# Will this change to a Trainium2 kernel pass its check?

The kernel runs 3 model parts in a row (bitnet, griffin, tinyllama) on the 8 cores of one Trainium2 chip. It is written with Tile and Bass and kept as a source tree under src/, which a build step joins into one file. The check builds it, runs it in the instruction-level simulator with the race detector on, and compares the outputs with a reference. The source before the change passes.

## The change

~~~diff
--- a/src/bitnet/attend.py
+++ b/src/bitnet/attend.py
@@ -3,7 +3,7 @@
 from src.bitnet.rope import rotate, turn_tables, values
 from src.common.arena import narrow
 from src.common.lines import section
-from src.common.softmax import soften
+from src.common.softmax import divide, exps, peaks, soften
 OP = mybir.AluOpType
 SPANS = (0, 128, 384)
 TURNED = (0, 320, 512)
@@ -19,18 +19,20 @@
     n = f.pe.up(inst)
     s.finish(f.pe, n, *halves, m.hT, bank)
     return n
-def score(f, m, s, head, rotated):
+def score(f, m, s, head, rotated=0):
     nc, q = f.nc, (m.q0, m.q1)[head % 2]
-    nc.tensor.wait_ge(f.dve.sem, rotated)
+    if rotated:
+        nc.tensor.wait_ge(f.dve.sem, rotated)
     for (t0, n), out in zip(TILES, score_rows(f, head)):
         keys = t0 + n
         nc.tensor.matmul(out, lhsT=q[:, t0 : t0 + n], rhs=m.k[:, :keys], start=True, stop=False)
         inst = nc.tensor.matmul(out[:, t0:keys], lhsT=f.consts.ident[:n, :n], rhs=f.consts.causal[:n, :n], start=False, stop=True)
     n = f.pe.up(inst)
     s.finish(f.pe, n, q, m.k, f.consts.ident, f.consts.causal, f.banks[2 * (head % 2)], f.banks[2 * (head % 2) + 1])
-def turn(f, m, s, head, soft):
+def turn(f, m, s, head, soft=0):
     nc, p, pT = f.nc, (m.p0, m.p1)[head % 2], (m.pT0, m.pT1)[head % 2]
-    nc.tensor.wait_ge(f.dve.sem, soft)
+    if soft:
+        nc.tensor.wait_ge(f.dve.sem, soft)
     view = narrow(f.banks[6], 576)
     for r, (r0, rn) in enumerate(TILES):
         for t in range(r, 3):
@@ -56,29 +58,44 @@
     nc.vector.wait_ge(f.pe.sem, n)
     n = f.dve.up(nc.vector.tensor_copy(out=out[:], in_=bank[:, :320]))
     s.finish(f.dve, n, out, bank)
+def bufs(m, head):
+    return ((m.swap0, m.t10, m.t20, m.q0), (m.swap1, m.t11, m.t21, m.q1))[head % 2]
+def softmax_of(f, m, head):
+    p, peak, total, inv = ((m.p0, m.peak0, m.sum0, m.inv0), (m.p1, m.peak1, m.sum1, m.inv1))[head % 2]
+    groups = [(n, 0, [(r, p[:n, at : at + r.shape[1]])]) for r, at, (_, n) in zip(score_rows(f, head), SPANS, TILES)]
+    return groups, peak, total, inv, [p, *f.banks[2 * (head % 2) : 2 * (head % 2) + 2]]
 def first(f, m, w, rides):
     with section(f, "bitnet_attend0") as s:
         made = turn_tables(f, m, s)
-        rotate(f, m, s, f.banks[3], m.swap1, m.t11, m.t21, m.k, tables=made, scale=SCALE)
+        rotate(f, m, s, f.banks[3], *bufs(m, 1)[:3], m.k, tables=made, scale=SCALE)
         ready = project(f, m, w, s, 0)
-        f.stream.issue(s, rides, after=(f.pe, ready))
+        f.stream.issue(s, rides)
         values(f, m, s)
-        rotated = rotate(f, m, s, f.banks[4], m.swap0, m.t10, m.t20, m.q0, ready=ready)
-        project(f, m, w, s, 1)
+        rotated = rotate(f, m, s, f.banks[4], *bufs(m, 0), ready=ready)
+        ready = project(f, m, w, s, 1)
         score(f, m, s, 0, rotated)
-def step(f, m, w, i, rides):
+        rotate(f, m, s, f.banks[5], *bufs(m, 1), ready=ready)
+def step(f, m, w, i):
     with section(f, f"bitnet_attend{i}") as s:
-        p, peak, total, inv = ((m.p0, m.peak0, m.sum0, m.inv0), (m.p1, m.peak1, m.sum1, m.inv1))[(i + 1) % 2]
-        if i < 3:
-            project(f, m, w, s, i + 1)
-        f.stream.issue(s, rides)
-        rows = [(n, 0, [(r, p[:n, at : at + r.shape[1]])]) for r, at, (_, n) in zip(score_rows(f, i - 1), SPANS, TILES)]
-        soft = soften(f, s, rows, peak, total, inv, [p, *f.banks[2 * ((i + 1) % 2) : 2 * ((i + 1) % 2) + 2]])
-        if i < 4:
-            bufs = ((m.swap0, m.t10, m.t20, m.q0), (m.swap1, m.t11, m.t21, m.q1))[i % 2]
-            rotated = rotate(f, m, s, f.banks[4 + i % 2], *bufs)
+        ready = project(f, m, w, s, i + 1)
+        soft = soften(f, s, *softmax_of(f, m, i - 1))
         turned = turn(f, m, s, i - 1, soft)
-        if i < 4:
-            score(f, m, s, i, rotated)
+        score(f, m, s, i)
+        rotate(f, m, s, f.banks[4 + (i + 1) % 2], *bufs(m, i + 1), ready=ready)
         mix(f, m, s, i - 1, turned)
+def last_softmaxes(f, m):
+    with section(f, "bitnet_attend3") as s:
+        score(f, m, s, 3)
+        scored = f.pe.at
+        two, three = softmax_of(f, m, 2), softmax_of(f, m, 3)
+        ready2 = peaks(f, s, two[0], two[1])
+        f.nc.vector.wait_ge(f.pe.sem, scored)
+        ready3 = peaks(f, s, three[0], three[1])
+        done2 = exps(f, s, two[0], ready2, two[1], two[2], two[4])
+        done3 = exps(f, s, three[0], ready3, three[1], three[2], three[4])
+        divide(f, s, two[0], done2, two[2], two[3], two[4])
+        divide(f, s, three[0], done3, three[2], three[3], three[4])
+def last_values(f, m, head):
+    with section(f, f"bitnet_attend_mix{head}") as s:
+        mix(f, m, s, head, turn(f, m, s, head))
 
--- a/src/bitnet/gate_up.py
+++ b/src/bitnet/gate_up.py
@@ -15,13 +15,13 @@
     for k in range(count):
         inst = f.nc.tensor.matmul(f.banks[j][:, :320], lhsT=stationary(t, k, j), rhs=z[:, k, :], start=first and k == 0, stop=last and k == count - 1)
     return inst
-def run(f, b, w, own, rides):
+def run(f, b, w, rides):
     nc = f.nc
     with section(f, "bitnet_gate") as s:
         for j in ORDER:
             inst = feed(f, b, w, j, 0, True, False)
             if j == ORDER[0]:
-                landed = f.stream.issue(s, own + rides, after=(f.pe, f.pe.up(inst)))[: len(own)]
+                f.stream.issue(s, rides, after=(f.pe, f.pe.up(inst)))
         c, total = f.consts, f.banks[7]
         parts = [(total[:, :320], c.ones32[:], (0, 320)), (total[:, :160], c.parity[:, 0, :], (320, 160)), (total[:, 160:320], c.parity[:, 1, :], (320, 160))]
         nc.scalar.wait_ge(f.pe.sem, spread(f, parts, b.stats))
@@ -30,9 +30,6 @@
         s.finish(f.pe, f.pe.at, b.stats, c.ones32, c.parity)
         nc.vector.wait_ge(f.act.sem, normed)
         for i, j in enumerate(ORDER):
-            if i < 2:
-                for line, count in landed[i::2]:
-                    nc.tensor.wait_ge(line.sem, count)
             feed(f, b, w, j, 1, False, False)
             ready = f.pe.up(feed(f, b, w, j, 2, False, True))
             if i % 2 or j == 6:
--- a/src/bitnet/lift.py
+++ b/src/bitnet/lift.py
@@ -29,13 +29,15 @@
         scale_tables(f, m)
         s.finish(f.pe, f.pe.at, *x, c.ident, w.wkv0, w.wkv1, f.banks[3], f.banks[6], m.hT)
         s.finish(f.act, f.act.at, m.junk, m.ss, m.rs, c.eps, *x)
-        s.finish(f.dve, f.dve.at, m.hT, m.ss, m.sum0, m.sum1, f.vectors.first_cols, *f.banks[:3])
+        s.finish(f.dve, f.dve.at, m.hT, f.vectors.first_cols, *f.banks[:3])
         s.finish(f.pool, f.pool.at, m.cs, m.css, m.rs)
+def clear(f, m):
+    with section(f, "bitnet_clear") as s:
+        for t in (m.ss, m.sum0, m.sum1):
+            f.dve.up(f.nc.vector.memset(t[:], 1.0))
+        s.finish(f.dve, f.dve.at, m.ss, m.sum0, m.sum1)
 def squares(f, m, x):
     nc = f.nc
-    f.dve.up(nc.vector.memset(m.sum0[:], 1.0))
-    f.dve.up(nc.vector.memset(m.sum1[:], 1.0))
-    nc.scalar.wait_ge(f.dve.sem, f.dve.up(nc.vector.memset(m.ss[:], 1.0)))
     for t, (_, n) in enumerate(TILES):
         if t:
             nc.scalar.wait_ge(f.act.sem, f.act.at)
--- a/src/common/ids.py
+++ b/src/common/ids.py
@@ -1,8 +1,8 @@
 class Ids:
     def __init__(self, nc):
         self.nc, self.kept = nc, {}
-    def read_all(self):
-        for engine in (self.nc.tensor, self.nc.vector, self.nc.scalar):
+    def read(self, *engines):
+        for engine in engines:
             self.pid(engine)
     def pid(self, engine):
         key = str(engine.engine)
--- a/src/common/softmax.py
+++ b/src/common/softmax.py
@@ -1,6 +1,6 @@
 from concourse import mybir
 ACT, OP, X = mybir.ActivationFunctionType, mybir.AluOpType, mybir.AxisListType.X
-def soften(f, s, groups, peak, total, inv, used, part=None):
+def peaks(f, s, groups, peak, part=None):
     nc, ready = f.nc, []
     for i, (n, scored, spans) in enumerate(groups):
         if scored:
@@ -14,24 +14,35 @@
         ready.append(at)
     if part is None:
         ready = [at] * len(groups)
+    return ready
+def exps(f, s, groups, ready, peak, total, used, part=None):
+    nc, done = f.nc, []
     for i, (n, _, spans) in enumerate(groups):
         nc.scalar.wait_ge(f.dve.sem, ready[i])
         for k, (score, p) in enumerate(spans):
             out = total[:n, i : i + 1] if len(spans) == 1 else part[:n, 4 * i + 2 + k : 4 * i + 3 + k]
-            ready[i] = f.act.up(nc.scalar.activation(out=p, in_=score, func=ACT.Exp, bias=peak[:n, i : i + 1], accum_out=out))
+            at = f.act.up(nc.scalar.activation(out=p, in_=score, func=ACT.Exp, bias=peak[:n, i : i + 1], accum_out=out))
+        done.append(at)
+    s.finish(f.act, f.act.at, peak, total if part is None else part, *used)
+    return done
+def divide(f, s, groups, done, total, inv, used, part=None):
+    nc = f.nc
     for i, (n, _, spans) in enumerate(groups):
         if len(spans) > 1:
-            nc.vector.wait_ge(f.act.sem, ready[i])
-            f.dve.up(nc.vector.tensor_reduce(out=total[:n, i : i + 1], in_=part[:n, 4 * i + 2 : 4 * i + 4], axis=X, op=OP.add))
-    nc.vector.wait_ge(f.act.sem, f.act.at)
-    nc.vector.wait_ge(f.dve.sem, f.dve.at)
+            nc.vector.wait_ge(f.act.sem, done[i])
+            at = f.dve.up(nc.vector.tensor_reduce(out=total[:n, i : i + 1], in_=part[:n, 4 * i + 2 : 4 * i + 4], axis=X, op=OP.add))
+    nc.vector.wait_ge(f.act.sem, done[-1])
+    if part is not None:
+        nc.vector.wait_ge(f.dve.sem, at)
     n = f.dve.up(nc.vector.reciprocal(out=inv[:, : len(groups)], in_=total[:, : len(groups)]))
     nc.vector.wait_ge(f.dve.sem, n)
     for i, (n, _, spans) in enumerate(groups):
         for _, p in spans:
             f.dve.up(nc.vector.tensor_scalar(out=p, in0=p, scalar1=inv[:n, i : i + 1], scalar2=None, op0=OP.mult))
-    tensors = [peak, total, *used] + ([part] if part is not None else [])
-    s.finish(f.act, f.act.at, *tensors)
-    s.finish(f.dve, f.dve.at, inv, *tensors)
+    s.finish(f.dve, f.dve.at, total, inv, *used, *([part] if part is not None else []))
     return f.dve.at
+def soften(f, s, groups, peak, total, inv, used, part=None):
+    ready = peaks(f, s, groups, peak, part)
+    done = exps(f, s, groups, ready, peak, total, used, part)
+    return divide(f, s, groups, done, total, inv, used, part)
 
--- a/src/common/stream.py
+++ b/src/common/stream.py
@@ -1,5 +1,5 @@
 from src.common.lines import Line, section
-RING = 4
+RING = 8
 class Stream:
     def __init__(self, f):
         self.f = f
--- /dev/null
+++ b/src/common/tables.py
@@ -0,0 +1,9 @@
+from src.common.lines import section
+LOGS = "natural_log_exp_and_others"
+CURVES = "gelu_apprx_tanh_and_others"
+def load(f, name):
+    f.nc.scalar.preload_act_table_set(name)
+def load_alone(f, name):
+    with section(f, "tables"):
+        load(f, name)
+
--- a/src/griffin/branches.py
+++ b/src/griffin/branches.py
@@ -1,6 +1,7 @@
 from concourse import mybir
 from src.common.lines import section
 from src.common.norm import inverse_root, spread
+from src.common.tables import CURVES, load
 from src.common.vectors import col, cols
 from src.griffin.config import WIDTH
 from src.griffin.feed import feed
@@ -22,6 +23,7 @@
         nc.vector.wait_ge(f.act.sem, normed)
         for i in (0, 1):
             convolve(f, g, s, i, ready[i])
+        load(f, CURVES)
         ready = [f.pe.up(feed(f, outs[2 + i], w.wy1, i, g.xG1, False, True)) for i in (0, 1)]
         s.finish(f.pe, f.pe.at, w.wu0, w.wy0, w.wu1, w.wy1, g.xG0, g.xG1)
         for i in (0, 1):
--- a/src/griffin/gate_up.py
+++ b/src/griffin/gate_up.py
@@ -1,6 +1,7 @@
 from concourse import mybir
 from src.common.lines import section
 from src.common.norm import inverse_root, spread
+from src.common.tables import CURVES, LOGS, load
 from src.griffin.config import WIDTH
 from src.griffin.feed import feed
 ACT, OP = mybir.ActivationFunctionType, mybir.AluOpType
@@ -15,6 +16,7 @@
                 f.stream.issue(s, rides, after=(f.pe, f.pe.up(inst)))
         nc.scalar.wait_ge(f.pe.sem, spread(f, [(outs[7], c.ones32[:], (0, 256))], g.stats))
         normed = inverse_root(f, g.rbc[:], outs[7], WIDTH)
+        load(f, CURVES)
         s.finish(f.pe, f.pe.at, g.stats, c.ones32)
         nc.vector.wait_ge(f.act.sem, normed)
         for n, j in enumerate(ORDER):
@@ -26,6 +28,7 @@
                 leave(f, g, s, n // 2, ready)
         s.finish(f.pe, ready, w.wmg0, w.wmu0, w.wmg1, w.wmu1, g.zG0, g.zG1)
         s.finish(f.act, f.act.at, c.eps)
+        load(f, LOGS)
 def leave(f, g, s, i, ready):
     nc = f.nc
     t, gel, v = ((g.t0, g.gel0, g.v0), (g.t1, g.gel1, g.v1))[i % 2]
--- a/src/griffin/gates.py
+++ b/src/griffin/gates.py
@@ -1,5 +1,6 @@
 from concourse import mybir
 from src.common.lines import section
+from src.common.tables import LOGS, load
 from src.griffin.feed import feed
 ACT, OP = mybir.ActivationFunctionType, mybir.AluOpType
 FLOOR = 2.0**-60
@@ -18,32 +19,35 @@
             nc.scalar.wait_ge(f.pe.sem, ready[j])
             f.act.up(nc.scalar.activation(out=out[:, j % 2, :], in_=f.banks[j][:, :256], func=ACT.Tanh, bias=half[:, j % 2 : j % 2 + 1], scale=0.5))
         s.finish(f.act, f.act.at, g.half_r, g.half_i, *f.banks[:4])
-        opened = f.act.at
-        for i in (0, 1):
-            one(f, g, s, i, opened)
-def one(f, g, s, i, opened):
-    nc = f.nc
-    keep, rest, open_, feed_, trail = (t[:, i, :] for t in (g.keep, g.rest, g.open, g.feed, g.trail))
-    u, m = (g.u0, g.u1)[i], (g.m0, g.m1)[i]
-    soft = g.soft[:, i : i + 1]
+        recur(f, g, s)
+def recur(f, g, s):
+    nc, opened = f.nc, f.act.at
+    load(f, LOGS)
+    us, ms = (g.u0, g.u1), (g.m0, g.m1)
+    keep, rest, gate, feeds, trail = ([t[:, i, :] for i in (0, 1)] for t in (g.keep, g.rest, g.open, g.feed, g.trail))
     nc.scalar.wait_ge(f.act.sem, opened)
-    kept = f.act.up(nc.scalar.activation(out=keep, in_=keep, func=ACT.Exp, scale=soft, bias=soft))
-    nc.vector.wait_ge(f.act.sem, kept)
-    at = f.dve.up(nc.vector.scalar_tensor_tensor(out=rest, in0=keep, scalar=-1.0, in1=keep, op0=OP.mult, op1=OP.mult))
-    nc.vector.wait_ge(f.dve.sem, at)
-    at = f.dve.up(nc.vector.tensor_scalar(out=rest, in0=rest, scalar1=1.0, scalar2=FLOOR, op0=OP.add, op1=OP.max))
-    nc.scalar.wait_ge(f.dve.sem, at)
-    n = f.act.up(nc.scalar.activation(out=rest, in_=rest, func=ACT.Ln))
-    nc.scalar.wait_ge(f.act.sem, n)
-    n = f.act.up(nc.scalar.activation(out=rest, in_=rest, func=ACT.Exp, scale=0.5, bias=f.consts.lnhalf[:]))
-    at = f.dve.up(nc.vector.scalar_tensor_tensor(out=feed_, in0=open_, scalar=1.0, in1=u[:], op0=OP.add, op1=OP.mult))
-    nc.vector.wait_ge(f.act.sem, n)
-    nc.vector.wait_ge(f.dve.sem, at)
-    at = f.dve.up(nc.vector.tensor_tensor(out=feed_, in0=feed_, in1=rest, op=OP.mult))
-    nc.vector.wait_ge(f.dve.sem, at)
-    at = f.dve.up(nc.vector.tensor_tensor_scan(out=trail, data0=keep, data1=feed_, initial=0.0, op0=OP.mult, op1=OP.add))
-    nc.vector.wait_ge(f.dve.sem, at)
-    at = f.dve.up(nc.vector.tensor_tensor(out=m[:], in0=trail, in1=g.side[:, i, :], op=OP.mult))
-    s.finish(f.act, n, g.soft, f.consts.lnhalf)
-    s.finish(f.dve, at, u, m, g.keep, g.rest, g.open, g.feed, g.trail, g.side)
+    kept = [f.act.up(nc.scalar.activation(out=k, in_=k, func=ACT.Exp, scale=g.soft[:, i : i + 1], bias=g.soft[:, i : i + 1])) for i, k in enumerate(keep)]
+    nc.vector.wait_ge(f.act.sem, opened)
+    for i in (0, 1):
+        opened = f.dve.up(nc.vector.scalar_tensor_tensor(out=feeds[i], in0=gate[i], scalar=1.0, in1=us[i][:], op0=OP.add, op1=OP.mult))
+    ready = []
+    for i in (0, 1):
+        nc.vector.wait_ge(f.act.sem, kept[i])
+        at = f.dve.up(nc.vector.scalar_tensor_tensor(out=rest[i], in0=keep[i], scalar=-1.0, in1=keep[i], op0=OP.mult, op1=OP.mult))
+        nc.vector.wait_ge(f.dve.sem, at)
+        at = f.dve.up(nc.vector.tensor_scalar(out=rest[i], in0=rest[i], scalar1=1.0, scalar2=FLOOR, op0=OP.add, op1=OP.max))
+        nc.scalar.wait_ge(f.dve.sem, at)
+        nc.scalar.wait_ge(f.act.sem, f.act.up(nc.scalar.activation(out=rest[i], in_=rest[i], func=ACT.Ln)))
+        ready.append(f.act.up(nc.scalar.activation(out=rest[i], in_=rest[i], func=ACT.Exp, scale=0.5, bias=f.consts.lnhalf[:])))
+    for i in (0, 1):
+        nc.vector.wait_ge(f.act.sem, ready[i])
+        nc.vector.wait_ge(f.dve.sem, opened)
+        at = f.dve.up(nc.vector.tensor_tensor(out=feeds[i], in0=feeds[i], in1=rest[i], op=OP.mult))
+        nc.vector.wait_ge(f.dve.sem, at)
+        at = f.dve.up(nc.vector.tensor_tensor_scan(out=trail[i], data0=keep[i], data1=feeds[i], initial=0.0, op0=OP.mult, op1=OP.add))
+        nc.vector.wait_ge(f.dve.sem, at)
+        at = f.dve.up(nc.vector.tensor_tensor(out=ms[i][:], in0=trail[i], in1=g.side[:, i, :], op=OP.mult))
+        s.finish(f.dve, at, us[i], ms[i])
+    s.finish(f.act, f.act.at, g.soft, f.consts.lnhalf)
+    s.finish(f.dve, at, g.keep, g.rest, g.open, g.feed, g.trail, g.side)
 
--- a/src/schedule.py
+++ b/src/schedule.py
@@ -2,7 +2,7 @@
 from src.bitnet import loads as bitnet_loads
 from src.bitnet.config import SPEC as BITNET_SPEC
 from src.bitnet.plan import BACK, FRONT, WEIGHTS
-from src.common import consts, vectors, warm
+from src.common import consts, tables, vectors, warm
 from src.common.exchange import gather
 from src.common.frame import ORDERED
 from src.griffin import branches, gates, prepare
@@ -37,67 +37,73 @@
         griffin(f, b, g, gw, e, t, tw)
         tinyllama(f, e, t, tw)
 def bitnet(f, m, b, w, g, gw):
-    out, hidden, lower = bitnet_loads.out_weights(f, w), bitnet_loads.gate_weights(f, w), bitnet_loads.down_weights(f, w)
-    f.stream.load("bitnet_tokens", bitnet_loads.tokens(f, m) + [vectors.first_load(f)] + bitnet_loads.tables(f, m), engine=f.nc.scalar)
+    f.stream.load("bitnet_tokens", [vectors.first_load(f)] + bitnet_loads.tokens(f, m))
+    tables.load_alone(f, tables.LOGS)
+    f.stream.load("bitnet_tables", bitnet_loads.tables(f, m), engine=f.nc.scalar)
+    consts.make(f)
+    lift.clear(f, m)
+    f.ids.read(f.nc.tensor, f.nc.vector)
     f.stream.load("bitnet_heads", bitnet_loads.heads(f, w))
-    consts.make(f)
-    f.ids.read_all()
-    warm.wait(f, "start", 16)
     vectors.turn(f, True)
     lift.run(f, m, w)
     mixed = [t[:] for t in (m.mixG0, m.mixG1, m.mixG2, m.mixG3)]
+    mine = (m.mix0, m.mix1, m.mix2, m.mix3)
     with gather(f, mixed) as wire:
-        attend.first(f, m, w, bitnet_loads.own_columns(f, m) + out)
-        rides = ([vectors.rest_load(f)], hidden[:2], [], [])
-        for i in (1, 2, 3, 4):
-            if i == 4:
-                mix_out.early(f, m, w, 0)
-                mix_out.early(f, m, w, 1)
-            attend.step(f, m, w, i, rides[i - 1])
-            wire.send(mixed[i - 1], (m.mix0, m.mix1, m.mix2, m.mix3)[i - 1][:], EACH)
+        attend.first(f, m, w, bitnet_loads.own_columns(f, m) + [vectors.rest_load(f)] + bitnet_loads.out_weights(f, w))
+        f.stream.load("bitnet_hidden", bitnet_loads.gate_weights(f, w))
+        for i in (1, 2):
+            attend.step(f, m, w, i)
+            wire.send(mixed[i - 1], mine[i - 1][:], EACH)
+        down.clear_repeats(f, w)
+        f.stream.load("bitnet_down", bitnet_loads.down_weights(f, w))
+        attend.last_softmaxes(f, m)
+        f.stream.load("griffin_branches", griffin_loads.branches(f, gw))
+        for h in (2, 3):
+            mix_out.early(f, m, w, h - 2)
+            attend.last_values(f, m, h)
+            wire.send(mixed[h], mine[h][:], EACH)
     lift.turn_own(f, m)
     vectors.turn(f, False)
-    down.clear_repeats(f, w)
     with gather(f, [b.zG0[:], b.zG1[:], b.zG2[:], b.stats[:]]) as wire:
         mix_out.early(f, m, w, 2)
         mix_out.last(f, m, b, w)
         for landing, z in ((b.zG0, b.z0), (b.zG1, b.z1), (b.zG2, b.z2)):
             wire.send(landing[:], z[:], EACH)
         wire.send(b.stats[:], b.row[:1, :], ROW)
-    warm.wait(f, "z", 6)
+    warm.wait(f, "z", 4)
     low, high = b.remG[:64, 1:9, :], b.remG[64:, 0:8, :]
     with gather(f, [b.hidG0[:], b.hidG1[:], b.hidG2[:], low, high]) as wire:
-        gate_up.run(f, b, w, hidden[2:], lower + griffin_loads.gate_r(f, gw))
+        gate_up.run(f, b, w, griffin_loads.gate_r(f, gw) + griffin_loads.hidden(f, gw))
         for landing, hid in ((b.hidG0, b.hid0), (b.hidG1, b.hid1), (b.hidG2, b.hid2)):
             wire.send(landing[:], hid[:], EACH)
         wire.send(low, b.rem[:64, :], EACH)
         wire.send(high, b.rem[:64, :], EACH)
     prepare.run(f, g)
-    warm.wait(f, "hid", 8)
+    warm.wait(f, "hid", 10)
     with gather(f, [g.xG0[:], g.xG1[:], g.stats[:]]) as wire:
-        down.run(f, b, w, g, griffin_loads.branches(f, gw) + griffin_loads.gate_i(f, gw))
+        down.run(f, b, w, g, griffin_loads.gate_i(f, gw) + griffin_loads.out(f, gw))
         wire.send(g.xG0[:], g.z0[:], EACH)
         wire.send(g.xG1[:], g.z1[:], EACH)
         wire.send(g.stats[:], g.row[:1, :], ROW)
 def griffin(f, b, g, w, e, t, tw):
-    hidden = griffin_loads.hidden(f, w)
     k, v = tiny_loads.past(f, e)
     warm.wait(f, "x0", 14, bank=6)
     with gather(f, [g.uG0[:], g.uG1[:]]) as wire:
-        branches.run(f, g, w, griffin_loads.out(f, w) + hidden[:1])
+        branches.run(f, g, w, griffin_loads.down(f, w))
         wire.send(g.uG0[:], g.u0[:], EACH)
         wire.send(g.uG1[:], g.u1[:], EACH)
     back = f.place("bitnet_back", hand_back.PLAN)
     hand_back.turn(f, b, back)
     warm.wait(f, "u", 14)
     with gather(f, [g.mG0[:], g.mG1[:]]) as wire:
-        gates.run(f, g, w, hidden[1:2] + [k])
+        gates.run(f, g, w, [k])
         wire.send(g.mG0[:], g.m0[:], EACH)
         wire.send(g.mG1[:], g.m1[:], EACH)
     tiny_prepare.mask(f, e)
-    warm.wait(f, "m", 36)
+    f.ids.read(f.nc.scalar)
+    warm.wait(f, "m", 24)
     with gather(f, [g.zG0[:], g.zG1[:], g.stats[:]]) as wire:
-        griffin_mix_out.run(f, g, w, (b.y0, b.y1), hidden[2:])
+        griffin_mix_out.run(f, g, w, (b.y0, b.y1), [])
         wire.send(g.zG0[:], g.zb0[:], EACH)
         wire.send(g.zG1[:], g.zb1[:], EACH)
         wire.send(g.stats[:], g.row[:1, :], ROW)
@@ -109,7 +115,7 @@
     warm.wait(f, "z1", 18)
     landings = [x[:] for x in (g.hidG0, g.hidG1, g.hidG2, g.hidG3)]
     with gather(f, landings) as wire:
-        griffin_gate_up.run(f, g, w, griffin_loads.down(f, w) + tiny_loads.keys_values(f, tw) + tiny_loads.queries(f, tw))
+        griffin_gate_up.run(f, g, w, [v] + tiny_loads.keys_values(f, tw) + tiny_loads.queries(f, tw))
         for landing, hid in zip(landings, (g.hid0, g.hid1, g.hid2, g.hid3)):
             wire.send(landing, hid[:], EACH)
     hand_back.store(f, own, shared)
@@ -117,7 +123,7 @@
     tiny_prepare.rotation(f, t)
     warm.wait(f, "hid2", 18)
     with gather(f, [t.xG[:], e.stats[:]]) as wire:
-        griffin_down.run(f, g, w, e, [v] + tiny_loads.out(f, tw))
+        griffin_down.run(f, g, w, e, tiny_loads.out(f, tw))
         wire.send(t.xG[:], e.z[:], "R p j t -> S p R j t")
         wire.send(e.stats[:], e.row[:1, :], ROW)
     residual.turn(f, g, e)
~~~

## Review

The diff moves score(), turn() and rotate() in src/bitnet/attend.py and drops two waits by default arguments. This look starts from that hunk: which engine writes and reads q0, q1, the score banks and banks 4 to 7, and what waits do project, score, turn and mix hold before the change?

~~~text
$ cat -n src/bitnet/attend.py | sed -n '1,80p'
1	from concourse import mybir
2	from src.bitnet.config import SCALE, TILES
3	from src.bitnet.rope import rotate, turn_tables, values
4	from src.common.arena import narrow
5	from src.common.lines import section
6	from src.common.softmax import soften
7	OP = mybir.AluOpType
8	SPANS = (0, 128, 384)
9	TURNED = (0, 320, 512)
10	def score_rows(f, head):
11	    a, b = f.banks[2 * (head % 2)], f.banks[2 * (head % 2) + 1]
12	    return a[:, 0:128], a[:, 128:384], b[:64, 0:320]
13	def project(f, m, w, s, head):
14	    bank, halves = f.banks[4 + head % 2], (w.wq0, w.wq1, w.wq2, w.wq3)[2 * (head // 2) :][:2]
15	    for k in range(20):
16	        t = halves[k // 10]
17	        at = 128 * (head % 2)
18	        inst = f.nc.tensor.matmul(bank[:, :320], lhsT=t[:, k % 10, at : at + 128], rhs=m.hT[:, k, :], start=k == 0, stop=k == 19)
19	    n = f.pe.up(inst)
20	    s.finish(f.pe, n, *halves, m.hT, bank)
21	    return n
22	def score(f, m, s, head, rotated):
23	    nc, q = f.nc, (m.q0, m.q1)[head % 2]
24	    nc.tensor.wait_ge(f.dve.sem, rotated)
25	    for (t0, n), out in zip(TILES, score_rows(f, head)):
26	        keys = t0 + n
27	        nc.tensor.matmul(out, lhsT=q[:, t0 : t0 + n], rhs=m.k[:, :keys], start=True, stop=False)
28	        inst = nc.tensor.matmul(out[:, t0:keys], lhsT=f.consts.ident[:n, :n], rhs=f.consts.causal[:n, :n], start=False, stop=True)
29	    n = f.pe.up(inst)
30	    s.finish(f.pe, n, q, m.k, f.consts.ident, f.consts.causal, f.banks[2 * (head % 2)], f.banks[2 * (head % 2) + 1])
31	def turn(f, m, s, head, soft):
32	    nc, p, pT = f.nc, (m.p0, m.p1)[head % 2], (m.pT0, m.pT1)[head % 2]
33	    nc.tensor.wait_ge(f.dve.sem, soft)
34	    view = narrow(f.banks[6], 576)
35	    for r, (r0, rn) in enumerate(TILES):
36	        for t in range(r, 3):
37	            t0, n = TILES[t]
38	            at = SPANS[t] + r0
39	            out = view[:rn, TURNED[r] + t0 - r0 : TURNED[r] + t0 - r0 + n]
40	            inst = nc.tensor.transpose(out, p[:n, at : at + rn], f.consts.ident[:n, :n])
41	    n = f.pe.up(inst)
42	    s.finish(f.pe, n, p, f.consts.ident)
43	    nc.scalar.wait_ge(f.pe.sem, n)
44	    f.act.up(nc.scalar.copy(out=pT[:, :512], in_=view[:, :512]))
45	    n = f.act.up(nc.scalar.copy(out=pT[:64, 512:576], in_=view[:64, 512:576]))
46	    s.finish(f.act, n, f.banks[6])
47	    return n
48	def mix(f, m, s, head, turned):
49	    nc, pT, bank, out = f.nc, (m.pT0, m.pT1)[head % 2], f.banks[7], (m.mix0, m.mix1, m.mix2, m.mix3)[head]
50	    nc.tensor.wait_ge(f.act.sem, turned)
51	    for r, (r0, rn) in enumerate(TILES):
52	        span = 320 - r0
53	        inst = nc.tensor.matmul(bank[:, r0:320], lhsT=m.v[:rn, r, :], rhs=pT[:rn, TURNED[r] : TURNED[r] + span], start=r == 0, stop=r == 2)
54	    n = f.pe.up(inst)
55	    s.finish(f.pe, n, pT, m.v)
56	    nc.vector.wait_ge(f.pe.sem, n)
57	    n = f.dve.up(nc.vector.tensor_copy(out=out[:], in_=bank[:, :320]))
58	    s.finish(f.dve, n, out, bank)
59	def first(f, m, w, rides):
60	    with section(f, "bitnet_attend0") as s:
61	        made = turn_tables(f, m, s)
62	        rotate(f, m, s, f.banks[3], m.swap1, m.t11, m.t21, m.k, tables=made, scale=SCALE)
63	        ready = project(f, m, w, s, 0)
64	        f.stream.issue(s, rides, after=(f.pe, ready))
65	        values(f, m, s)
66	        rotated = rotate(f, m, s, f.banks[4], m.swap0, m.t10, m.t20, m.q0, ready=ready)
67	        project(f, m, w, s, 1)
68	        score(f, m, s, 0, rotated)
69	def step(f, m, w, i, rides):
70	    with section(f, f"bitnet_attend{i}") as s:
71	        p, peak, total, inv = ((m.p0, m.peak0, m.sum0, m.inv0), (m.p1, m.peak1, m.sum1, m.inv1))[(i + 1) % 2]
72	        if i < 3:
73	            project(f, m, w, s, i + 1)
74	        f.stream.issue(s, rides)
75	        rows = [(n, 0, [(r, p[:n, at : at + r.shape[1]])]) for r, at, (_, n) in zip(score_rows(f, i - 1), SPANS, TILES)]
76	        soft = soften(f, s, rows, peak, total, inv, [p, *f.banks[2 * ((i + 1) % 2) : 2 * ((i + 1) % 2) + 2]])
77	        if i < 4:
78	            bufs = ((m.swap0, m.t10, m.t20, m.q0), (m.swap1, m.t11, m.t21, m.q1))[i % 2]
79	            rotated = rotate(f, m, s, f.banks[4 + i % 2], *bufs)
80	        turned = turn(f, m, s, i - 1, soft)
~~~

attend.py lines 10-58 show PE writing score banks and bank 6 transposes, ACT copying bank 6, DVE copying bank 7, with f.pe, f.act and f.dve semaphores as waits inside a section. The import on line 5 names src.common.lines, and several hunks of the diff use section or s.finish: how do section, finish, Stream.issue and up order one section after another?

~~~text
$ grep -rnE . src/common/lines.py
1:from contextlib import contextmanager
2:class Line:
3:    def __init__(self, tc, name):
4:        self.sem, self.at = tc.alloc_semaphore(name), 0
5:    def up(self, inst, by=1):
6:        inst.then_inc(self.sem, by)
7:        self.at += by
8:        return self.at
9:class Section:
10:    def __init__(self):
11:        self.done = {}
12:    def finish(self, line, value, *tensors):
13:        self.done.setdefault((line.sem, value), []).extend(t[:] for t in tensors)
14:@contextmanager
15:def section(f, name):
16:    lines = f.engines + f.stream.ring
17:    for line in lines:
18:        line.at = 0
19:    s = Section()
20:    with f.tc.tile_critical(name=name, done=s.done):
21:        yield s
22:        for line in lines:
23:            if line.at:
24:                s.done.setdefault((line.sem, line.at), [])
~~~

The rotate calls in the attend.py hunk lead to the import of rotate, turn_tables and values from src.bitnet.rope on line 3. Which banks, tiles and semaphore waits does rotate use when it receives ready, tables or neither, and which bank does values write and read?

~~~text
$ grep -rnE . src/bitnet/rope.py
1:from concourse import mybir
2:from src.bitnet.config import TILES
3:from src.common.arena import narrow
4:OP = mybir.AluOpType
5:def turn_tables(f, m, s):
6:    nc = f.nc
7:    view = narrow(f.banks[0], 640).rearrange("p (i t) -> p i t", i=2)
8:    for i in (0, 1):
9:        for t, (t0, n) in enumerate(TILES):
10:            inst = nc.tensor.transpose(view[:, i, t0 : t0 + n], m.css[:n, i, t, :], f.consts.ident[:n, :n])
11:    n = f.pe.up(inst)
12:    nc.scalar.wait_ge(f.pe.sem, n)
13:    n = f.act.up(nc.scalar.copy(out=m.turns[:], in_=view))
14:    s.finish(f.pe, f.pe.at, m.css, f.consts.ident)
15:    s.finish(f.act, n, f.banks[0])
16:    return n
17:def rotate(f, m, s, bank, swap, t1, t2, out, ready=0, tables=0, scale=None):
18:    nc = f.nc
19:    if ready:
20:        nc.scalar.wait_ge(f.pe.sem, ready)
21:    f.act.up(nc.scalar.copy(out=swap[0:64, :], in_=bank[64:128, :320]))
22:    n = f.act.up(nc.scalar.copy(out=swap[64:128, :], in_=bank[0:64, :320]))
23:    nc.vector.wait_ge(f.act.sem, max(n, tables))
24:    cos, sin = m.turns[:, 0, :], m.turns[:, 1, :]
25:    if scale is None:
26:        f.dve.up(nc.vector.tensor_tensor(out=t2[:], in0=swap[:], in1=sin, op=OP.mult))
27:        n = f.dve.up(nc.vector.tensor_tensor(out=t1[:], in0=bank[:, :320], in1=cos, op=OP.mult))
28:    else:
29:        f.dve.up(nc.vector.scalar_tensor_tensor(out=t2[:], in0=swap[:], scalar=scale, in1=sin, op0=OP.mult, op1=OP.mult))
30:        n = f.dve.up(nc.vector.scalar_tensor_tensor(out=t1[:], in0=bank[:, :320], scalar=scale, in1=cos, op0=OP.mult, op1=OP.mult))
31:    s.finish(f.dve, n, bank)
32:    nc.vector.wait_ge(f.dve.sem, n)
33:    n = f.dve.up(nc.vector.tensor_tensor(out=out[:], in0=t1[:], in1=t2[:], op=OP.add))
34:    s.finish(f.dve, n, swap, t1, t2, out, m.turns)
35:    return n
36:def values(f, m, s):
37:    nc = f.nc
38:    view = narrow(f.banks[7], 384).rearrange("p (t e) -> p t e", t=3)
39:    f.act.up(nc.scalar.copy(out=m.vT[:], in_=f.banks[6][:, :320]))
40:    s.finish(f.act, f.act.at, f.banks[6])
(49 lines in all)
~~~

lines.py lines 14-24 show each section is one tile_critical with counters reset at entry. rope.py lines 17-35 show rotate has ACT write swap and DVE read it. In the new first(), swap1, t11 and t21 serve twice in one section, so the ACT overwrite of swap1 is a hazard. Do lines 36-49 of values make ACT or PE wait for DVE?

~~~text
$ cat -n src/bitnet/rope.py | sed -n '17,49p'
17	def rotate(f, m, s, bank, swap, t1, t2, out, ready=0, tables=0, scale=None):
18	    nc = f.nc
19	    if ready:
20	        nc.scalar.wait_ge(f.pe.sem, ready)
21	    f.act.up(nc.scalar.copy(out=swap[0:64, :], in_=bank[64:128, :320]))
22	    n = f.act.up(nc.scalar.copy(out=swap[64:128, :], in_=bank[0:64, :320]))
23	    nc.vector.wait_ge(f.act.sem, max(n, tables))
24	    cos, sin = m.turns[:, 0, :], m.turns[:, 1, :]
25	    if scale is None:
26	        f.dve.up(nc.vector.tensor_tensor(out=t2[:], in0=swap[:], in1=sin, op=OP.mult))
27	        n = f.dve.up(nc.vector.tensor_tensor(out=t1[:], in0=bank[:, :320], in1=cos, op=OP.mult))
28	    else:
29	        f.dve.up(nc.vector.scalar_tensor_tensor(out=t2[:], in0=swap[:], scalar=scale, in1=sin, op0=OP.mult, op1=OP.mult))
30	        n = f.dve.up(nc.vector.scalar_tensor_tensor(out=t1[:], in0=bank[:, :320], scalar=scale, in1=cos, op0=OP.mult, op1=OP.mult))
31	    s.finish(f.dve, n, bank)
32	    nc.vector.wait_ge(f.dve.sem, n)
33	    n = f.dve.up(nc.vector.tensor_tensor(out=out[:], in0=t1[:], in1=t2[:], op=OP.add))
34	    s.finish(f.dve, n, swap, t1, t2, out, m.turns)
35	    return n
36	def values(f, m, s):
37	    nc = f.nc
38	    view = narrow(f.banks[7], 384).rearrange("p (t e) -> p t e", t=3)
39	    f.act.up(nc.scalar.copy(out=m.vT[:], in_=f.banks[6][:, :320]))
40	    s.finish(f.act, f.act.at, f.banks[6])
41	    nc.tensor.wait_ge(f.act.sem, f.act.at)
42	    for t, (t0, n) in enumerate(TILES):
43	        inst = nc.tensor.transpose(view[:n, t, :], m.vT[:, t0 : t0 + n], f.consts.ident[:])
44	    n = f.pe.up(inst)
45	    s.finish(f.pe, n, m.vT, f.consts.ident)
46	    nc.vector.wait_ge(f.pe.sem, n)
47	    for t, (_, n) in enumerate(TILES):
48	        f.dve.up(nc.vector.tensor_scalar(out=m.v[:n, t, :], in0=view[:n, t, :], scalar1=m.rs[:n, t : t + 1], scalar2=None, op0=OP.mult))
49	    s.finish(f.dve, f.dve.at, m.v, m.rs, f.banks[7])
~~~

Lines 36-49 show no ACT or PE wait on DVE in values: PE waits ACT on line 41, DVE waits PE on line 46. So swap1's DVE read on line 29 and the second ACT write of swap1 stay without an order in the printed code. Which library files and lines define what the race detector treats as ordered?

~~~text
$ grep -rnE '[Rr]ace.?(detect|cond|check)|happens.before|vector.clock' lib/concourse
(library or docs, not printed)
~~~

The previous look asks how the detector orders accesses; its answer is not part of this note. rope.py line 33 adds t1 and t2 on DVE, and the new first() overwrites t11 and t21 on DVE later in the section. What do the docs pages say about one engine's own order and about critical sections?

~~~text
$ grep -rnE '[Rr]ace|tile_critical|in.order|same engine' docs
(library or docs, not printed)
~~~

The docs hits were not printed either. Open: swap1's WAR, and t11 and t21 reused on DVE. Does this stub state which orders count: semaphore edges only, an engine's own program order, or simulated time?

~~~text
$ cat -n lib/concourse/race_detector.pyi | sed -n '1,80p'
(library or docs, not printed)
~~~

The part of the stub that was read names RaceCondition; it does not show whether an engine's own program order counts. The diff raises RING to 8 and drops after= in first(). Which engine issues the loads, what does issue wait for, and could it order ACT after DVE there?

~~~text
$ cat -n src/common/stream.py | sed -n '1,60p'
1	from src.common.lines import Line, section
2	RING = 4
3	class Stream:
4	    def __init__(self, f):
5	        self.f = f
6	        self.ring = [Line(f.tc, f"load{i}") for i in range(RING)]
7	        self.turn = 0
8	    def issue(self, s, loads, after=None, engine=None):
9	        landed = []
10	        engine = engine or self.f.nc.sync
11	        if after and loads:
12	            engine.wait_ge(after[0].sem, after[1])
13	        for tensor, parts in loads:
14	            line = self.ring[self.turn % RING]
15	            self.turn += 1
16	            if line.at:
17	                engine.wait_ge(line.sem, line.at)
18	            for out, src in parts:
19	                line.up(engine.dma_start(out=out, in_=src), 16)
20	            s.finish(line, line.at, tensor)
21	            landed.append((line, line.at))
22	        return landed
23	    def load(self, name, loads, engine=None):
24	        with section(self.f, name) as s:
25	            self.issue(s, loads, engine=engine)
~~~

stream.py lines 8-25 show loads issued on sync by default, with no wait by ACT, so they leave swap1's hazard open. The diff also moves griffin_branches, griffin hidden and down loads earlier. Where are swap1, the gw weights and the bitnet weights placed, and which plans share their bytes?

~~~text
$ grep -rnE 'swap1|\bwu0\b|f\.place\(|def place|PLAN\b|BACK\b|FRONT\b|WEIGHTS\b|wmg0|wmd|offset' src
src/griffin/down.py:13:        weights = (w.wmd0, w.wmd1, w.wmd2, w.wmd3)
src/griffin/down.py:19:        ready = [f.pe.up(feed(f, out, w.wmd3, i, landed[3], False, True)) for i, out in enumerate(outs)]
src/griffin/plan.py:2:PLAN = {
src/griffin/plan.py:34:    PLAN[f"xG{_j}"] = ("pair", 4096 * _j, [128, 8, 256])
src/griffin/plan.py:35:    PLAN[f"uG{_j}"] = ("pair", 8192 + 4096 * _j, [128, 8, 256])
src/griffin/plan.py:36:    PLAN[f"mG{_j}"] = ("pair", 4096 * _j, [128, 8, 256])
src/griffin/plan.py:37:    PLAN[f"zG{_j}"] = ("pair", 8192 + 4096 * _j, [128, 8, 256])
src/griffin/plan.py:39:        PLAN[f"{_n}{_j}"] = ("tail", 15360 + 1024 * (3 * _j + _i), [128, 256], F32)
src/griffin/plan.py:41:    PLAN[f"hid{_j}"] = ("work", (2048, 2560, 3072, 0)[_j], [128, 256])
src/griffin/plan.py:42:    PLAN[f"hidG{_j}"] = ("wide", 4096 * _j, [128, 8, 256])
src/griffin/plan.py:43:WEIGHTS = {
src/griffin/plan.py:51:    "wmd": ("side", 0, 4, 256),
src/griffin/plan.py:53:WEIGHTS = {f"{n}{j}": (zone, at + 16 * cols * j, [128, 8, cols]) for n, (zone, at, count, cols) in WEIGHTS.items() for j in range(count)}
src/griffin/branches.py:14:            inst = feed(f, out, (w.wu0, w.wy0)[j // 2], j % 2, g.xG0, True, False)
src/griffin/branches.py:26:        s.finish(f.pe, f.pe.at, w.wu0, w.wy0, w.wu1, w.wy1, g.xG0, g.xG1)
src/griffin/loads.py:6:    u, y = pieces(f, (w.wu0, w.wu1), "griffin_w_u"), pieces(f, (w.wy0, w.wy1), "griffin_w_y")
src/griffin/loads.py:15:    g, u = pieces(f, (w.wmg0, w.wmg1), "griffin_w_mgate"), pieces(f, (w.wmu0, w.wmu1), "griffin_w_mup")
src/griffin/loads.py:18:    return pieces(f, (w.wmd0, w.wmd1, w.wmd2, w.wmd3), "griffin_w_mdown")
src/griffin/hand_back.py:3:PLAN = {"own": ("work", 6912, [128, 2, 256])}
src/griffin/gate_up.py:13:            inst = feed(f, outs[j], (w.wmg0, w.wmu0)[j // 4], j % 4, g.zG0, True, False)
src/griffin/gate_up.py:27:        s.finish(f.pe, ready, w.wmg0, w.wmu0, w.wmg1, w.wmu1, g.zG0, g.zG1)
src/schedule.py:4:from src.bitnet.plan import BACK, FRONT, WEIGHTS
src/schedule.py:15:from src.griffin.plan import PLAN as GRIFFIN
src/schedule.py:16:from src.griffin.plan import WEIGHTS as GRIFFIN_WEIGHTS
src/schedule.py:25:from src.tinyllama.plan import WEIGHTS as TINYLLAMA_WEIGHTS
src/schedule.py:31:    m, b, w = f.place("front", FRONT), f.place("back", BACK), f.place("bitnet_w", WEIGHTS)
src/schedule.py:32:    g, gw = f.place("griffin", GRIFFIN), f.place("griffin_w", GRIFFIN_WEIGHTS)
src/schedule.py:33:    e, t, tw = f.place("early", EARLY), f.place("late", LATE), f.place("tinyllama_w", TINYLLAMA_WEIGHTS)
src/schedule.py:34:    f.vectors = f.place("vector", vectors.PLAN)
src/schedule.py:90:    back = f.place("bitnet_back", hand_back.PLAN)
src/schedule.py:124:    back = f.place("griffin_back", griffin_back.PLAN)
src/common/arena.py:29:    def place(self, name, zone, at, shape, dtype=BF16):
src/common/arena.py:34:        return self.nc.alloc_sbuf_tensor_at(name, list(shape), dtype, offset=self.base + STARTS[zone] + at)
src/common/arena.py:35:    def place_all(self, prefix, table):
src/common/arena.py:36:        return Places({name: self.place(f"{prefix}_{name}", *row) for name, row in table.items()})
src/common/frame.py:16:    def place(self, prefix, table):
src/common/consts.py:6:PLAN = {
src/common/consts.py:20:    c = f.consts = f.place("const", PLAN)
src/common/vectors.py:4:PLAN = {
src/tinyllama/plan.py:35:WEIGHTS = {
(71 lines in all)
~~~

The grep showed fixed offsets through alloc_sbuf_tensor_at in arena.py line 34, and wmd at zone side offset 0, but its 71 matches were cut before bitnet's rows. From schedule.py line 4 the bitnet plan follows. In src/bitnet/plan.py, are swap1, t11, t21 one buffer each, and which zones hold w and the attention tiles?

~~~text
$ cat -n src/bitnet/plan.py | sed -n '1,75p'
1	from src.common.arena import F32
2	FRONT = {
3	    "x0": ("stem", 0, [128, 2560]),
4	    "x1": ("stem", 5120, [128, 2560]),
5	    "x2": ("stem", 10240, [128, 2560]),
6	    "hT": ("stem", 15360, [128, 20, 320]),
7	    "junk": ("work", 0, [128, 2560]),
8	    "cs": ("work", 5120, [128, 2, 3, 64]),
9	    "css": ("work", 6656, [128, 2, 3, 128]),
10	    "turns": ("work", 8192, [128, 2, 320]),
11	    "ss": ("work", 9472, [128, 4], F32),
12	    "rs": ("work", 9504, [128, 4], F32),
13	    "xo": ("work", 9536, [128, 3, 256]),
14	    "xs": ("work", 11072, [128, 2, 128]),
15	    "xT": ("work", 12736, [128, 800]),
16	    "k": ("pair", 5120, [128, 320]),
17	    "vT": ("pair", 5760, [128, 320]),
18	    "v": ("pair", 6400, [128, 3, 128]),
19	}
20	for _b in (0, 1):
21	    for _i, _n in enumerate(("swap", "t1", "t2", "q")):
22	        FRONT[f"{_n}{_b}"] = ("pair", 2560 * _b + 640 * _i, [128, 320])
23	    FRONT[f"p{_b}"] = ("pair", 7168 + 1408 * _b, [128, 704])
24	    FRONT[f"pT{_b}"] = ("pair", 9984 + 1152 * _b, [128, 576])
25	    FRONT[f"peak{_b}"] = ("pair", 14848 + 96 * _b, [128, 4], F32)
26	    FRONT[f"sum{_b}"] = ("pair", 14880 + 96 * _b, [128, 4], F32)
27	    FRONT[f"inv{_b}"] = ("pair", 14912 + 96 * _b, [128, 4], F32)
28	for _h in range(4):
29	    FRONT[f"mix{_h}"] = ("pair", 12288 + 640 * _h, [128, 320])
30	    FRONT[f"mixG{_h}"] = ("wide", 5120 * _h, [128, 8, 320])
31	BACK = {
32	    "x1": ("work", 0, [128, 800], F32),
33	    "z0": ("work", 3200, [128, 320]),
34	    "z1": ("work", 3840, [128, 320]),
35	    "z2": ("work", 4480, [128, 160]),
36	    "sq": ("work", 4800, [128, 800]),
37	    "rbc": ("work", 6400, [128, 320], F32),
38	    "rem": ("work", 9600, [128, 320]),
39	    "y0": ("work", 10240, [128, 320]),
40	    "y1": ("work", 10880, [128, 320]),
41	    "y2": ("work", 11520, [128, 160]),
42	    "stats": ("last", 16384, [8, 480], F32),
43	    "row": ("last", 18304, [8, 480], F32),
44	    "zG0": ("stem", 0, [128, 8, 320]),
45	    "zG1": ("stem", 5120, [128, 8, 320]),
46	    "zG2": ("stem", 10240, [128, 8, 160]),
47	    "remG": ("wide", 15360, [128, 9, 320]),
48	}
49	for _j in range(3):
50	    BACK[f"hid{_j}"] = ("work", 7680 + 640 * _j, [128, 320])
51	    BACK[f"hidG{_j}"] = ("wide", 5120 * _j, [128, 8, 320])
52	for _b in (0, 1):
53	    for _i, _n in enumerate(("g", "g2", "u")):
54	        BACK[f"{_n}{_b}"] = ("pair", 1280 * (3 * _b + _i), [128, 320], F32)
55	WEIGHTS = {
56	    "wkv0": ("front", 0, [128, 10, 256]),
57	    "wkv1": ("front", 5120, [128, 10, 256]),
58	    "wg0": ("deep", 0, [128, 8, 496]),
59	    "wu0": ("deep", 7936, [128, 8, 368]),
60	    "wg1": ("deep", 13824, [128, 8, 496]),
61	    "wu1": ("deep", 21760, [128, 8, 368]),
62	    "wg2": ("deep", 27648, [128, 4, 496]),
63	    "wu2": ("deep", 31616, [128, 4, 368]),
64	    "wd3": ("tail", 18432, [128, 4, 384]),
65	}
66	for _i in range(4):
67	    WEIGHTS[f"wq{_i}"] = ("front", 10240 + 5120 * _i, [128, 10, 256])
68	    WEIGHTS[f"wo{_i}"] = ("side", 3840 * _i, [128, 5, 384])
69	for _j in range(3):
70	    WEIGHTS[f"wd{_j}"] = ("tail", 6144 * _j, [128, 8, 384])
~~~

bitnet/plan.py lines 20-22 give swap1, t11 and t21 one buffer each in zone pair, so swap1's two uses share bytes; w lies in zones front, deep, tail and side. Griffin's own weights are open, because griffin hidden now loads inside bitnet gate_up, a reader of wg and wu. Which zones and offsets do lines 1-56 give them?

~~~text
$ cat -n src/griffin/plan.py | sed -n '1,56p'
1	from src.common.arena import F32
2	PLAN = {
3	    "diag": ("fix", 3200, [128, 2, 4, 128]),
4	    "stats": ("last", 20160, [8, 256], F32),
5	    "soft": ("fix", 5248, [128, 2], F32),
6	    "half_r": ("fix", 5280, [128, 2], F32),
7	    "half_i": ("fix", 5312, [128, 2], F32),
8	    "bsum": ("fix", 5344, [128, 2], F32),
9	    "row": ("last", 18240, [8, 256], F32),
10	    "tmp": ("fix", 5376, [128, 2], F32),
11	    "z0": ("work", 4864, [128, 256]),
12	    "z1": ("work", 5376, [128, 256]),
13	    "sq": ("work", 3840, [128, 2, 256]),
14	    "rbc": ("work", 5888, [128, 256], F32),
15	    "p": ("work", 6912, [128, 2, 260]),
16	    "u0": ("work", 7968, [128, 256]),
17	    "u1": ("work", 8480, [128, 256]),
18	    "side": ("work", 8992, [128, 2, 256]),
19	    "m0": ("work", 0, [128, 256]),
20	    "m1": ("work", 512, [128, 256]),
21	    "zb0": ("work", 1024, [128, 256]),
22	    "zb1": ("work", 1536, [128, 256]),
23	    "x1": ("work", 11840, [128, 2, 256], F32),
24	    "branch": ("tail", 15360, [128, 2, 256], F32),
25	    "keep": ("tail", 15360, [128, 2, 256], F32),
26	    "rest": ("tail", 17408, [128, 2, 256], F32),
27	    "open": ("tail", 19456, [128, 2, 256], F32),
28	    "feed": ("wide", 16384, [128, 2, 256], F32),
29	    "trail": ("wide", 18432, [128, 2, 256], F32),
30	    "yy0": ("work", 4864, [128, 256]),
31	    "yy1": ("work", 5376, [128, 256]),
32	}
33	for _j in (0, 1):
34	    PLAN[f"xG{_j}"] = ("pair", 4096 * _j, [128, 8, 256])
35	    PLAN[f"uG{_j}"] = ("pair", 8192 + 4096 * _j, [128, 8, 256])
36	    PLAN[f"mG{_j}"] = ("pair", 4096 * _j, [128, 8, 256])
37	    PLAN[f"zG{_j}"] = ("pair", 8192 + 4096 * _j, [128, 8, 256])
38	    for _i, _n in enumerate(("t", "gel", "v")):
39	        PLAN[f"{_n}{_j}"] = ("tail", 15360 + 1024 * (3 * _j + _i), [128, 256], F32)
40	for _j in range(4):
41	    PLAN[f"hid{_j}"] = ("work", (2048, 2560, 3072, 0)[_j], [128, 256])
42	    PLAN[f"hidG{_j}"] = ("wide", 4096 * _j, [128, 8, 256])
43	WEIGHTS = {
44	    "wu": ("last", 0, 2, 256),
45	    "wy": ("last", 8192, 2, 256),
46	    "wr": ("stem", 19968, 2, 256),
47	    "wi": ("stem", 0, 2, 256),
48	    "wo": ("stem", 8192, 2, 256),
49	    "wmg": ("front", 0, 2, 512),
50	    "wmu": ("front", 16384, 2, 512),
51	    "wmd": ("side", 0, 4, 256),
52	}
53	WEIGHTS = {f"{n}{j}": (zone, at + 16 * cols * j, [128, 8, cols]) for n, (zone, at, count, cols) in WEIGHTS.items() for j in range(count)}
~~~

Lines 43-53 put griffin hidden (wmg, wmu) in zone front and branches in zone last, while bitnet's wg and wu sit in deep. That separates them only if the zones themselves do not overlap. From arena.py line 34, which adds STARTS[zone], what are the starts, so that last, front, deep, side and pair can be compared?

~~~text
$ cat -n src/common/arena.py | sed -n '1,40p'
1	from concourse import mybir
2	BF16, F32 = mybir.dt.bfloat16, mybir.dt.float32
3	BYTES = {BF16: 2, F32: 4}
4	SIZES = {
5	    "fix": 6144,
6	    "stem": 28160,
7	    "front": 32768,
8	    "work": 14336,
9	    "wide": 21120,
10	    "side": 16384,
11	    "pair": 16384,
12	    "deep": 34816,
13	    "tail": 21504,
14	    "last": 21184,
15	}
16	def _starts():
17	    out, at = {}, 0
18	    for zone, size in SIZES.items():
19	        out[zone] = at
20	        at += size
21	    return out, at
22	STARTS, TOTAL = _starts()
23	class Arena:
24	    def __init__(self, nc, stack):
25	        self.nc = nc
26	        self.base = (nc.sbuf_base + 31) // 32 * 32
27	        stack.enter_context(nc.sbuf_tensor("arena", [128, TOTAL + 32], mybir.dt.uint8))
28	        self.banks = [nc.alloc_psum_tensor(f"bank{i}", [128, 512], F32) for i in range(8)]
29	    def place(self, name, zone, at, shape, dtype=BF16):
30	        size = BYTES[dtype]
31	        for n in shape[1:]:
32	            size *= n
33	        assert at % 32 == 0 and at + size <= SIZES[zone], f"{name}: {at} + {size} is past the end of {zone}"
34	        return self.nc.alloc_sbuf_tensor_at(name, list(shape), dtype, offset=self.base + STARTS[zone] + at)
35	    def place_all(self, prefix, table):
36	        return Places({name: self.place(f"{prefix}_{name}", *row) for name, row in table.items()})
37	class Places:
38	    def __init__(self, tensors):
39	        self.__dict__.update(tensors)
40	def narrow(bank, cols):
~~~

arena.py lines 4-22 lay the zones end to end, so front, last, deep, side and pair share no bytes; griffin hidden in front is apart from bitnet wg and wu in deep. The question that weighs most is swap1 in first(): does the checked run report the ACT overwrite that the printed waits leave unordered with the DVE read?

## Verdict

1. The change moves head 1's rotate from step(1), a section of its own, into first(). swap1, t11 and t21 then serve both k and q1 within bitnet_attend0; bitnet/plan.py lines 20-22 give one buffer each.
2. Before, the section boundary with rope.py line 34's finish of swap stood between the uses. Now rope.py line 20, under the test on line 19, has ACT wait for PE at project(1).
3. rope.py line 29 has DVE read swap1 for k; lines 21-22 have ACT write swap1 again. PE reaches project(1) after project(0) and values' transposes, whose only wait, line 41, is for ACT. score(0), which waits for DVE, follows project(1). ACT waits for PE on line 12 and at the two projects. No printed wait leads from DVE's read to ACT's write: a write after read without order. The k rotate likely ends earlier in time, but that is no order.
4. t11 and t21 are both written and read by DVE; whether DVE's own order suffices was not read, so this stays open, with less weight.
5. Griffin branches use zone last, hidden uses front; arena.py lines 4-22 keep them apart from deep. Bitnet stats at last 16384 begin where wy ends, 8192 + 2 * 4096.
6. The loads issued in first() run on sync (the default on stream.py line 10) and do not order ACT. Table preloads, the id reads and the cleared sums were not opened and stay open.
7. The swap1 race weighs most: likely a data race report.

Forecast: data race.

## The check

~~~text
tile_stack_bitnet_griffin_tinyllama.py: 44 modules, 1641 lines
E   concourse.bass_interp.WorkerRaceCondition: Worker process crashed during simulation: 1 (exit code 1), 2 (exit code 1), 3 (exit code 1), 4 (exit code 1), 5 (exit code 1), 6 (exit code 1), 7 (exit code 1), 8 (exit code 1)
E   Worker 1 raised bass_rust.RaceCondition: Single-core race (core 0)
E   WRITE(timed_kernel/front_swap1_119) without proper synchronization with prior op READ(timed_kernel/front_swap1_119) which is DVE instruction #18, but this WRITE is only synchronized with DVE instructions through #17.
E   Prior Instruction I-555 : DVE TensorScalarPtr wait:S[dve]>=17 out=[dt.bfloat16@timed_kernel/front_t21_121_set:[[320, 128], [1, 320]]] in=[dt.bfloat16@timed_kernel/front_swap1_119_set:[[320, 128], [1, 320]], 0.088388348, dt.bfloat16@timed_kernel/front_turns_101_set+320:[[640, 128], [1, 320]]] op0=AluOpType.mult reverse0=False op1=AluOpType.mult reverse1=False apply_transpose=False is_tensor_scalar_addr=False is_scalar_tensor_tensor=True is_tensor_tensor_scan=False negate_second_output=False  update:S[dve]++1 layer=timed_kernel
E   Current Instruction I-650 : ACT TensorCopy wait:S[pe]>=16 out=[dt.bfloat16@timed_kernel/front_swap1_119_set:[[320, 64], [1, 320]]] in=[dt.float32@bank5_set+32768:[[512, 64], [1, 320]]]  update:S[act]++1 layer=timed_kernel
E   Prior READ AP: PhysicalAccessPattern(ap=[[320, 128], [1, 320]], offset=0, dtype=dt.bfloat16, dynamic_ap_info=None, memref='timed_kernel/front_swap1_119', memsetref='timed_kernel/front_swap1_119_set', shape_register=None, bass_ap=None)
E   Current WRITE AP: PhysicalAccessPattern(ap=[[320, 64], [1, 320]], offset=0, dtype=dt.bfloat16, dynamic_ap_info=None, memref='timed_kernel/front_swap1_119', memsetref='timed_kernel/front_swap1_119_set', shape_register=None, bass_ap=None)
E   Shadow view of prior READ:274
E   Shadow view of current WRITE:263
E   Prior Instruction Traceback:
E     File "test_sim_stack_bitnet_griffin_tinyllama.py", line 1161, in test_tile_stack_bitnet_griffin_tinyllama
E       _rtest()
E     File "test_sim_stack_bitnet_griffin_tinyllama.py", line 867, in test_tile_stack_bitnet_griffin_tinyllama
E       _ret = tile_stack_bitnet_griffin_tinyllama_kernel(tc, ins, outs)
E     File "src/main.py:8, in tile_stack_bitnet_griffin_tinyllama_kernel
E       schedule__run(common_frame__Frame(tc, ins, outs, stack))
E     File "src/schedule.py:36, in schedule__run
E       schedule__bitnet(f, m, b, w, g, gw)
E     File "src/schedule.py:52, in schedule__bitnet
E       bitnet_attend__first(f, m, w, bitnet_loads__own_columns(f, m) + [common_vectors__rest_load(f)] + bitnet_loads__out_weights(f, w))
E     File "src/bitnet/attend.py:70, in bitnet_attend__first
E       bitnet_rope__rotate(f, m, s, f.banks[3], *bitnet_attend__bufs(m, 1)[:3], m.k, tables=made, scale=bitnet_config__SCALE)
E     File "src/bitnet/rope.py:29, in bitnet_rope__rotate
E       f.dve.up(nc.vector.scalar_tensor_tensor(out=t2[:], in0=swap[:], scalar=scale, in1=sin, op0=bitnet_rope__OP.mult, op1=bitnet_rope__OP.mult))
E   Current Instruction Traceback:
E     File "test_sim_stack_bitnet_griffin_tinyllama.py", line 1161, in test_tile_stack_bitnet_griffin_tinyllama
E       _rtest()
E     File "test_sim_stack_bitnet_griffin_tinyllama.py", line 867, in test_tile_stack_bitnet_griffin_tinyllama
E       _ret = tile_stack_bitnet_griffin_tinyllama_kernel(tc, ins, outs)
E     File "src/main.py:8, in tile_stack_bitnet_griffin_tinyllama_kernel
E       schedule__run(common_frame__Frame(tc, ins, outs, stack))
E     File "src/schedule.py:36, in schedule__run
E       schedule__bitnet(f, m, b, w, g, gw)
E     File "src/schedule.py:52, in schedule__bitnet
E       bitnet_attend__first(f, m, w, bitnet_loads__own_columns(f, m) + [common_vectors__rest_load(f)] + bitnet_loads__out_weights(f, w))
E     File "src/bitnet/attend.py:77, in bitnet_attend__first
E       bitnet_rope__rotate(f, m, s, f.banks[5], *bitnet_attend__bufs(m, 1), ready=ready)
E     File "src/bitnet/rope.py:21, in bitnet_rope__rotate
E       f.act.up(nc.scalar.copy(out=swap[0:64, :], in_=bank[64:128, :320]))
E   caused by RuntimeError: in instruction I-650: OpDebugInfo(OpDebugInfoData { op_name: None, tensorizer_id: None, filename: Some("tile_stack_bitnet_griffin_tinyllama.py"), lineno: Some(367), bass_funcname: Some("bitnet_rope__rotate"), kernel_name: Some("test_tile_stack_bitnet_griffin_tinyllama:timed_kernel"), 
E   (The other workers' errors are in this exception's `raised`, and on stderr.)
1 failed
~~~

## Finding the cause

The run reported the swap1 race: ACT's write at rope.py line 21, from attend.py line 77, against DVE's read at line 29, from attend.py line 70. ACT was synchronized with DVE only through instruction 17, and the read is 18. Does one ACT wait for the k rotate's DVE count before the second use let the kernel pass?

The message names front_swap1: DVE instruction 18 reads it at rope.py line 29, for k, called at attend.py line 70. ACT instruction I-650 overwrites it at rope.py line 21, called at attend.py line 77; the wait printed on it is for PE at 16. The section's code gives PE no wait for DVE before project(1); by the message, the write is synchronized with DVE only through 17. The change moved head 1's rotate into first(), beside the k rotate that uses the same swap1; a section boundary separated the two before. The patch keeps the early rotate and has ACT wait for the DVE count that the k rotate returns, which comes after the read. The k rotate has DVE wait for earlier ACT copies (rope.py line 23) and for DVE itself (line 32), so no cycle shows in the printed lines.

~~~diff
--- a/src/bitnet/attend.py
+++ b/src/bitnet/attend.py
@@ -67,13 +67,14 @@
 def first(f, m, w, rides):
     with section(f, "bitnet_attend0") as s:
         made = turn_tables(f, m, s)
-        rotate(f, m, s, f.banks[3], *bufs(m, 1)[:3], m.k, tables=made, scale=SCALE)
+        keyed = rotate(f, m, s, f.banks[3], *bufs(m, 1)[:3], m.k, tables=made, scale=SCALE)
         ready = project(f, m, w, s, 0)
         f.stream.issue(s, rides)
         values(f, m, s)
         rotated = rotate(f, m, s, f.banks[4], *bufs(m, 0), ready=ready)
         ready = project(f, m, w, s, 1)
         score(f, m, s, 0, rotated)
+        f.nc.scalar.wait_ge(f.dve.sem, keyed)
         rotate(f, m, s, f.banks[5], *bufs(m, 1), ready=ready)
 def step(f, m, w, i):
     with section(f, f"bitnet_attend{i}") as s:
~~~

The swap1 race is likely gone, since ACT's second write then follows DVE's read through the DVE semaphore. The kernel likely passes; what was not opened, such as the table preloads and the ids reads, could still raise a second error.

~~~text
tile_stack_bitnet_griffin_tinyllama.py: 44 modules, 1642 lines
Relative error of output 0 in the simulator: 6.139e-03
Relative error of output 1 in the simulator: 7.780e-03
Relative error of output 2 in the simulator: 7.723e-03
1 passed
~~~

The fix was run again with one part left out at a time (lines of the changed kernel):
- src/bitnet/attend.py:70: needed; without it: E   NameError: name 'keyed' is not defined
- src/bitnet/attend.py:77: needed; without it: E   concourse.bass_interp.WorkerRaceCondition: Worker process crashed during simulation: 1 (exit code 1), 2 (exit code 1), 3 (exit code 1), 4 (exit code 1), 5 (exit code 1), 6 (exit code 1), 7 (exit c

## Why

The change calls rotate for head 1 in first() of src/bitnet/attend.py, so swap1 serves k and then q1 inside bitnet_attend0; before, step(1) made the second use in a later section. For k, DVE reads swap1 at src/bitnet/rope.py line 29. For q1, ACT overwrites it at line 21 after waiting for PE at project(1); in the section's code, PE has no wait for DVE up to project(1), ACT none before the overwrite. The run raised RaceCondition on front_swap1: the write was synchronized with DVE through instruction 17, the read is 18. With ACT waiting for keyed on f.dve.sem, the kernel passed; without that line, WorkerRaceCondition returned.

In these runs, ACT's overwrite of swap1 failed after PE waits alone, and held with a section boundary or ACT's wait for DVE between.

Read before the verdict: src/bitnet/attend.py:1-80, src/bitnet/rope.py:17-49, lib/concourse/race_detector.pyi:1-80, src/common/stream.py:1-60, src/bitnet/plan.py:1-75, src/griffin/plan.py:1-56, src/common/arena.py:1-40.
